# Will this change to a Trainium2 kernel pass its check?

The kernel runs 3 model parts in a row (wan, longf, mobilellm) on the 8 cores of one Trainium2 chip. It is written with Tile and Bass and kept as a source tree under src/, which a build step joins into one file. The check builds it, runs it in the instruction-level simulator with the race detector on, and compares the outputs with a reference. The source before the change passes.

## The change

~~~diff
--- a/src/schedule.py
+++ b/src/schedule.py
@@ -15,17 +15,20 @@
     at = [load.name for load in second].index("l_down0")
     return first + second[:at] + third[:1] + second[at:] + third[1:]
 def begin(kit):
-    sb, sync, act = kit.sb, kit.nc.sync, kit.nc.scalar
+    sb, sync, pool = kit.sb, kit.nc.sync, kit.nc.gpsimd
     with section(kit, "loads") as s:
         mod.load(kit, s)
         norm.load(kit, s, 0, sync, kit.pid_sp)
+        s.prefetch(2)
         norm.load(kit, s, 1, sync, kit.pid_sp)
         s.prefetch(4)
-        w_bias.load(kit, s, act)
-        consts.load(kit, s, act, kit.pid_act)
-        norm.load_rope(kit, s, act, kit.pid_act)
-        s.load("load_b", sb["mem"], [(sb["mem"][:], kit.ins["wan_mem"][:, :])], act)
-        s.prefetch(RING_SLOTS - 4)
+        w_bias.load(kit, s, pool)
+        consts.load(kit, s, pool, kit.pid_pool)
+        s.load("load_b", sb["mem"], [(sb["mem"][:], kit.ins["wan_mem"][:, :])], sync)
+        s.prefetch(RING_SLOTS - 6)
+def rope_loads(kit):
+    with section(kit, "rotary loads") as s:
+        norm.load_rope(kit, s, kit.nc.gpsimd, kit.pid_pool)
 def late_loads(kit):
     with section(kit, "late loads") as s:
         w_bias.load_late(kit, s, kit.nc.scalar)
@@ -35,6 +38,7 @@
     begin(kit)
     consts.build(kit)
     mod.first(kit)
+    rope_loads(kit)
     nc.scalar.preload_act_table_set(EXP_SET)
     norm.run(kit)
     norm.rope_tables(kit)
@@ -104,7 +108,7 @@
         kit.sb = Arena(ctx, nc, rows, wan.STAGES + longf.STAGES + mobilellm.STAGES)
         kit.ps = kit.sb.ps
         kit.sems = {name: tc.alloc_semaphore(name) for name in ("pe", "dve", "act", "pool", "sp", *GROUPS_OF_LOADS)}
-        kit.pid_sp, kit.pid_act = nc.sync.partition_id(), nc.scalar.partition_id()
+        kit.pid_sp, kit.pid_act, kit.pid_pool = nc.sync.partition_id(), nc.scalar.partition_id(), nc.gpsimd.partition_id()
         kit.stream = Stream(kit, join_loads(wan.loads(kit), longf.loads(kit), mobilellm.loads(kit)))
         wan_layer(kit)
         longf_layer(kit)
~~~

## Review

The diff moves loads in begin from the scalar queue to gpsimd and sync, splits prefetch counts and postpones norm.load_rope behind mod.first. Which order do the surrounding calls in src/schedule.py have?

~~~text
$ cat -n src/schedule.py | sed -n '1,75p'
1	from contextlib import ExitStack
2	from src.common import consts
3	from src.common.arena import RING_SLOTS, Arena
4	from src.common.base import EXP_SET, Kit
5	from src.common.exchange import collect, on_rank0
6	from src.common.lines import section
7	from src.common.stream import Stream
8	from src.longf import attention as l_attention, config as longf, enter as l_enter, rows as l_rows
9	from src.mobilellm import attention as m_attention, config as mobilellm, enter as m_enter, rows as m_rows
10	from src.wan import attention as w_attention, bias as w_bias, config as wan, cross, cross_output, ffn, mod, norm, output, qkv, query
11	from src.wan.tokens import own, rows_of
12	FIRST, LAST = wan.STAGES[0], mobilellm.STAGES[-1]
13	GROUPS_OF_LOADS = ("load_a", "load_x0", "load_x1", "load_b", "load_c", "load_d", "load_e", "load_f", "load_g", "load_h")
14	def join_loads(first, second, third):
15	    at = [load.name for load in second].index("l_down0")
16	    return first + second[:at] + third[:1] + second[at:] + third[1:]
17	def begin(kit):
18	    sb, sync, act = kit.sb, kit.nc.sync, kit.nc.scalar
19	    with section(kit, "loads") as s:
20	        mod.load(kit, s)
21	        norm.load(kit, s, 0, sync, kit.pid_sp)
22	        norm.load(kit, s, 1, sync, kit.pid_sp)
23	        s.prefetch(4)
24	        w_bias.load(kit, s, act)
25	        consts.load(kit, s, act, kit.pid_act)
26	        norm.load_rope(kit, s, act, kit.pid_act)
27	        s.load("load_b", sb["mem"], [(sb["mem"][:], kit.ins["wan_mem"][:, :])], act)
28	        s.prefetch(RING_SLOTS - 4)
29	def late_loads(kit):
30	    with section(kit, "late loads") as s:
31	        w_bias.load_late(kit, s, kit.nc.scalar)
32	        s.load("load_e", kit.sb["x_own"], own(kit.sb["x_own"], kit.ins["wan_x"], kit.pid_act), kit.nc.scalar)
33	def wan_layer(kit):
34	    nc = kit.nc
35	    begin(kit)
36	    consts.build(kit)
37	    mod.first(kit)
38	    nc.scalar.preload_act_table_set(EXP_SET)
39	    norm.run(kit)
40	    norm.rope_tables(kit)
41	    qkv.queries(kit)
42	    qkv.keys(kit)
43	    qkv.values(kit)
44	    qkv.turned_keys(kit)
45	    qkv.turned_queries(kit)
46	    late_loads(kit)
47	    w_attention.run(kit)
48	    mod.spread(kit)
49	    output.run(kit)
50	    query.run(kit)
51	    cross.run(kit)
52	    cross_output.run(kit)
53	    with section(kit, "longf loads") as s:
54	        l_enter.load(kit, s, nc.scalar)
55	    ffn.up(kit)
56	    ffn.send(kit, 0)
57	    ffn.keep_own(kit, 0)
58	    l_enter.vectors(kit)
59	    l_enter.hand_over(kit)
60	    ffn.send(kit, 1)
61	    ffn.keep_own(kit, 1)
62	def longf_layer(kit):
63	    nc, sb = kit.nc, kit.sb
64	    nc.scalar.preload_act_table_set(EXP_SET)
65	    l_attention.project(kit)
66	    halves = [sb["y0_lo"], sb["y0_hi"]]
67	    y0 = nc.dram_tensor("y0_whole", list(kit.outs[0].shape), wan.BF)
68	    collect(kit, y0[:, :], lambda r: rows_of(y0, halves, r))
69	    l_attention.attend(kit)
70	    with section(kit, "mobilellm loads") as s:
71	        m_enter.load(kit, s, nc.scalar)
72	    l_rows.output(kit)
73	    store_whole(kit, 0, y0, rows_of(y0, halves, 0))
74	    m_enter.tables(kit)
75	    l_rows.up(kit)
~~~

Line 35 runs begin, line 36 consts.build and line 40 norm.rope_tables; lines 23 and 28 sum to RING_SLOTS prefetches, and 2 + 4 + RING_SLOTS - 6 gives the same. What section, load and prefetch do is not shown. Line 6 imports section from src/common/lines.py: how does it order loads, count semaphores and place waits?

~~~text
$ cat -n src/common/lines.py | sed -n '1,75p'
1	from contextlib import contextmanager
2	class Line:
3	    def __init__(self, engine, sem):
4	        self.engine, self.sem, self.n = engine, sem, 0
5	    def did(self, inst, by=1):
6	        inst.then_inc(self.sem, by)
7	        self.n += by
8	        return self.n
9	    def after(self, line, n=None):
10	        self.engine.wait_ge(line.sem, line.n if n is None else n)
11	class Section:
12	    def __init__(self, kit):
13	        nc, sem = kit.nc, kit.sems
14	        self.kit, self.done, self.loaded, self.read, self.groups = kit, {}, {}, {}, {}
15	        self.pe, self.dve, self.act = Line(nc.tensor, sem["pe"]), Line(nc.vector, sem["dve"]), Line(nc.scalar, sem["act"])
16	        self.pool, self.sp = Line(nc.gpsimd, sem["pool"]), Line(nc.sync, sem["sp"])
17	    def finish(self, line, *tensors, n=None):
18	        self.done.setdefault((line.sem, line.n if n is None else n), []).extend(t[:] for t in tensors)
19	    def load(self, group, tensor, parts, engine=None):
20	        engine = engine or self.kit.nc.sync
21	        sem = self.kit.sems[group]
22	        entry = self.groups.setdefault(group, [sem, 0, []])
23	        for dst, src in parts:
24	            engine.dma_start(out=dst, in_=src).then_inc(sem, 16)
25	            entry[1] += 16
26	        entry[2].append(tensor)
27	    def weights(self, name, line=None):
28	        stream = self.kit.stream
29	        slot = stream.slot(name)
30	        if slot in self.loaded:
31	            (line or self.pe).engine.wait_ge(stream.sems[slot], self.loaded[slot])
32	        return stream.get(name)
33	    def drop(self, name, line=None, n=None):
34	        stream, line = self.kit.stream, line or self.pe
35	        n = line.n if n is None else n
36	        slot = stream.slot(name)
37	        self.read[slot] = (line, n)
38	        self.sp.after(line, n)
39	        count = stream.release_into(name, self.loaded.get(slot, 0))
40	        if count:
41	            self.loaded[slot] = count
42	    def prefetch(self, count):
43	        stream = self.kit.stream
44	        for _ in range(count):
45	            slot, n = stream.start_into()
46	            self.loaded[slot] = n
47	    def keep(self, *names):
48	        stream = self.kit.stream
49	        for name in names:
50	            self.read[stream.slot(name)] = (self.pe, self.pe.n)
51	    def close(self):
52	        stream = self.kit.stream
53	        for slot, (line, n) in self.read.items():
54	            if slot not in self.loaded:
55	                self.finish(line, stream.slots[slot], n=n)
56	        for line in (self.pe, self.dve, self.act, self.pool, self.sp):
57	            if line.n:
58	                self.done.setdefault((line.sem, line.n), [])
59	        for sem, n, tensors in self.groups.values():
60	            self.done.setdefault((sem, n), []).extend(t[:] for t in tensors)
61	        for slot, n in self.loaded.items():
62	            self.done.setdefault((stream.sems[slot], n), []).append(stream.slots[slot][:])
63	@contextmanager
64	def section(kit, name):
65	    s = Section(kit)
66	    with kit.tc.tile_critical(name=name, done=s.done):
67	        yield s
68	        s.close()
~~~

Section.load (lines 19-26) adds 16 per part to a group's own semaphore; the count starts at 0 in each Section, and close (59-60) publishes it as done. Whether two sections may share a group is open. Line 26 of src/schedule.py calls norm.load_rope: which groups and tiles do norm.load and load_rope use, and who reads them?

~~~text
$ cat -n src/wan/norm.py | sed -n '1,80p'
1	from src.common.base import ACT, ALU
2	from src.common.lines import section
3	from src.common.norms import moments, normalize, rsqrt, stats
4	from src.common.warm import warm
5	from src.wan import config as C
6	from src.wan.mod import apply_first
7	from src.wan.tokens import half
8	def load(kit, s, piece, engine, pid):
9	    x = kit.sb["x_half"]
10	    s.load(f"load_x{piece}", x, half(x, kit.ins["wan_x"], pid % 2, slice(2 * piece, 2 * piece + 2)), engine)
11	def load_rope(kit, s, engine, pid):
12	    for name in ("cos", "sin"):
13	        s.load("load_d", kit.sb[name], half(kit.sb[name], kit.ins[f"wan_{name}"], pid % 2), engine)
14	def run(kit):
15	    nc, sb = kit.nc, kit.sb
16	    with section(kit, "wan first norm") as s:
17	        pe, dve, act = s.pe, s.dve, s.act
18	        st = [sb["ln_stat"][:, 21 * i:21 * i + 21] for i in range(C.TILES)]
19	        normal, turned, emptied = {}, {}, {}
20	        def measure(i):
21	            for c in range(3):
22	                stats(s, sb["x_half"][:, i, :], st[i], c, 3)
23	            moments(s, st[i], 3)
24	            act.after(dve)
25	            rsqrt(s, st[i][:, 20:21], st[i][:, 19:20], "eps6")
26	        def divide(i, n):
27	            dve.after(act, n)
28	            x = sb["x_half"][:, i, :]
29	            normal[i] = normalize(s, x, x, st[i][:, 18:19], st[i][:, 20:21])
30	        def turn(b, k):
31	            j = 12 * b + k
32	            p = kit.bank16(j % 4)[:, 0:256]
33	            if j >= 4:
34	                pe.after(*emptied[j - 4])
35	            for a in range(2):
36	                i = 2 * b + a
37	                last = nc.tensor.transpose(p[:, a * 128:(a + 1) * 128], sb["x_half"][:, i, k * 128:(k + 1) * 128], sb["ident"][:])
38	            turned[j] = pe.did(last)
39	        def modulate(b, k):
40	            j = 12 * b + k
41	            p, out = kit.bank16(j % 4)[:, 0:256], sb[f"h_t{b}"][:, k, :]
42	            scale, shift = sb["mod"][:, 12 + k:13 + k], sb["mod"][:, k:k + 1]
43	            line = (act, dve)[k % 2]
44	            line.after(pe, turned[j])
45	            if line is dve:
46	                n = dve.did(nc.vector.tensor_scalar(out=out, in0=p, scalar1=scale, scalar2=shift, op0=ALU.mult, op1=ALU.add))
47	            else:
48	                n = act.did(nc.scalar.activation(out, p, ACT.Identity, scale=scale, bias=shift))
49	            emptied[j] = (line, n)
50	            if k >= C.KT - 2:
51	                s.finish(line, sb[f"h_t{b}"])
52	        measure(0)
53	        a0 = act.n
54	        measure(1)
55	        divide(0, a0)
56	        divide(1, act.n)
57	        warm(kit, s, 4, 8)
58	        ready = apply_first(kit, s, kit.bank(7)[:, 0:24])
59	        act.after(dve, ready)
60	        pe.after(dve, normal[1])
61	        for k in range(4):
62	            turn(0, k)
63	        measure(2)
64	        a2 = act.n
65	        for k in range(C.KT):
66	            modulate(0, k)
67	            if k + 4 < C.KT:
68	                turn(0, k + 4)
69	            if k == 5:
70	                measure(3)
71	                a3 = act.n
72	        divide(2, a2)
73	        divide(3, a3)
74	        pe.after(dve, normal[3])
75	        for k in range(C.KT):
76	            turn(1, k)
77	            if k >= 3:
78	                modulate(1, k - 3)
79	        for k in range(C.KT - 3, C.KT):
80	            modulate(1, k)
~~~

load_rope (lines 11-13) puts cos and sin in group load_d, and load puts x_half in load_x0 or load_x1; readers of cos and sin are not in those lines. Opening hazard: a group semaphore shared by two sections or two queues. Which loads use each group, which engine issues them, and who calls partition-dependent or prefetch code?

~~~text
$ grep -rnE 'load_[a-hx]|sb\["(cos|sin|mem)"\]|pid_|partition_id|start_into|"(cos|sin|mem)"|gpsimd' src
src/wan/norm.py:10:    s.load(f"load_x{piece}", x, half(x, kit.ins["wan_x"], pid % 2, slice(2 * piece, 2 * piece + 2)), engine)
src/wan/norm.py:12:    for name in ("cos", "sin"):
src/wan/norm.py:13:        s.load("load_d", kit.sb[name], half(kit.sb[name], kit.ins[f"wan_{name}"], pid % 2), engine)
src/wan/norm.py:88:            s.dve.did(nc.vector.tensor_copy(sb["cos2"][:, :, :, a], sb["cos"][:]))
src/wan/norm.py:89:            s.dve.did(nc.vector.tensor_scalar(out=sb["sin2"][:, :, :, a], in0=sb["sin"][:], scalar1=-1.0 if a == 0 else 1.0, scalar2=None, op0=ALU.mult))
src/wan/norm.py:90:        s.finish(s.dve, sb["cos"], sb["sin"], sb["cos2"], sb["sin2"])
src/wan/bias.py:5:    s.load("load_c", sb["brow_g"], [(sb["brow_g"][row:row + 1, col:col + 384], ins[f"wan_{name}"][:].unsqueeze(0)) for name, (row, col) in GROUPED.items()], engine)
src/wan/bias.py:7:        s.load("load_c", sb[name], [(sb[name][:], ins[f"wan_{src}"][:].partition_broadcast(128))], engine)
src/wan/bias.py:10:    s.load("load_e", sb["brow"], [(sb["brow"][32 * i:32 * i + 1, :], ins[f"wan_{name}"][:].unsqueeze(0)) for i, name in enumerate(WIDE)], engine)
src/wan/bias.py:11:    s.load("load_e", sb["g_cq"], [(sb["g_cq"][:], ins["wan_g_cqn"][:].partition_broadcast(128))], engine)
src/wan/config.py:24:    ("mem", [128, D], BF, "w_mod", "w_qkv"), ("mem_t", [128, KT, 128], BF, "w_qkv", "w_qkv"),
src/wan/config.py:31:    ("cos", [128, TILES, 64], BF, "w_mod", "w_ln"), ("sin", [128, TILES, 64], BF, "w_mod", "w_ln"),
src/wan/config.py:55:    ins, pid, out = kit.ins, kit.pid_sp, []
src/wan/mod.py:7:    s.load("load_a", sb["cond_rows"], [(sb["cond_rows"][:], ins["wan_cond"][:, :].rearrange("o (a b) -> (o a) b", b=128))], act)
src/wan/mod.py:9:    s.load("load_a", rows, [
src/wan/memkv.py:19:            last = nc.tensor.transpose(p[:, j * 128:(j + 1) * 128], sb["mem"][:, k * 128:(k + 1) * 128], sb["ident"][:])
src/wan/memkv.py:22:    s.finish(s.pe, sb["mem"])
src/mobilellm/config.py:24:    ins, group, out = kit.ins, kit.pid_sp % 6, []
src/mobilellm/rows.py:69:        zeroed = {j: s.pool.did(nc.gpsimd.memset(sb[f"m_part{j}"][:, :, 0:C.FIRST], 0.0)) for j in range(3)}
src/mobilellm/enter.py:6:    for name in ("cos", "sin"):
src/mobilellm/enter.py:7:        s.load("load_h", kit.sb[f"m_{name}"], [(kit.sb[f"m_{name}"][:], kit.ins[f"mobilellm_{name}"][:, :].rearrange("(i p) d -> p i d", p=128))], engine)
src/schedule.py:13:GROUPS_OF_LOADS = ("load_a", "load_x0", "load_x1", "load_b", "load_c", "load_d", "load_e", "load_f", "load_g", "load_h")
src/schedule.py:21:        norm.load(kit, s, 0, sync, kit.pid_sp)
src/schedule.py:22:        norm.load(kit, s, 1, sync, kit.pid_sp)
src/schedule.py:25:        consts.load(kit, s, act, kit.pid_act)
src/schedule.py:26:        norm.load_rope(kit, s, act, kit.pid_act)
src/schedule.py:27:        s.load("load_b", sb["mem"], [(sb["mem"][:], kit.ins["wan_mem"][:, :])], act)
src/schedule.py:32:        s.load("load_e", kit.sb["x_own"], own(kit.sb["x_own"], kit.ins["wan_x"], kit.pid_act), kit.nc.scalar)
src/schedule.py:38:    nc.scalar.preload_act_table_set(EXP_SET)
src/schedule.py:64:    nc.scalar.preload_act_table_set(EXP_SET)
src/schedule.py:82:    nc.scalar.preload_act_table_set(EXP_SET)
src/schedule.py:107:        kit.pid_sp, kit.pid_act = nc.sync.partition_id(), nc.scalar.partition_id()
src/common/lines.py:16:        self.pool, self.sp = Line(nc.gpsimd, sem["pool"]), Line(nc.sync, sem["sp"])
src/common/lines.py:45:            slot, n = stream.start_into()
src/common/stream.py:35:    def start_into(self):
src/common/consts.py:16:    s.load("load_c", kit.sb["pick"], [(kit.sb["pick"][:], table[ds(pid % 2, 1), :, :].rearrange("a r c -> (a r) c"))], engine)
src/common/consts.py:24:            done = s.pool.did(nc.gpsimd.affine_select(out=sb[name][:], in_=sb[name][:], pattern=[[-sign, 128]], compare_op=op, fill=fill, base=0, channel_multiplier=sign))
src/longf/config.py:21:    ins, pid, out = kit.ins, kit.pid_sp, []
src/longf/enter.py:6:    sb, ins, pid = kit.sb, kit.ins, kit.pid_act
src/longf/enter.py:12:    s.load("load_f", rows, parts, engine)
(43 lines in all)
~~~

load_d appears at norm.py line 13 and load_b in schedule.py line 27; load_c is filled by bias.py lines 5 and 7 and consts.py line 16. Prefetch goes through stream.start_into. Line 24 of src/common/consts.py uses gpsimd. What does consts.load use, and what does build do on gpsimd behind the moved loads?

~~~text
$ cat -n src/common/consts.py | sed -n '1,50p'
1	import numpy as np
2	from src.common.base import ALU, BF, F32, ds
3	from src.common.lines import section
4	ROWS = [
5	    ("ident", [128, 128], BF), ("ident_f", [128, 128], F32), ("ones_sq", [128, 128], BF),
6	    ("eps6", [128, 1], F32), ("eps5", [128, 1], F32), ("pick", [72, 9], F32), ("heat", [128, 512], BF), ("lower", [128, 128], BF), ("upper", [128, 128], BF),
7	]
8	NEG = -1e30
9	def pick_table():
10	    out = np.zeros((2, 8, 9, 9), np.float32)
11	    for t in range(2):
12	        out[t, t::2] = np.eye(9)
13	    return out.reshape(2, 72, 9)
14	def load(kit, s, engine, pid):
15	    table = kit.nc.inline_tensor(pick_table())
16	    s.load("load_c", kit.sb["pick"], [(kit.sb["pick"][:], table[ds(pid % 2, 1), :, :].rearrange("a r c -> (a r) c"))], engine)
17	def build(kit):
18	    nc, sb = kit.nc, kit.sb
19	    with section(kit, "constants") as s:
20	        fills = (("heat", 0.5), ("ident", 1.0), ("ident_f", 1.0), ("lower", 0.0), ("upper", 0.0), ("ones_sq", 1.0), ("eps6", 1e-6), ("eps5", 1e-5))
21	        filled = {name: s.dve.did(nc.vector.memset(sb[name][:], value)) for name, value in fills}
22	        for name, op, sign, fill in (("ident", ALU.is_equal, 1, 0.0), ("ident_f", ALU.is_equal, 1, 0.0), ("lower", ALU.is_ge, 1, NEG), ("upper", ALU.is_ge, -1, NEG)):
23	            s.pool.after(s.dve, filled[name])
24	            done = s.pool.did(nc.gpsimd.affine_select(out=sb[name][:], in_=sb[name][:], pattern=[[-sign, 128]], compare_op=op, fill=fill, base=0, channel_multiplier=sign))
25	            s.finish(s.pool, sb[name], n=done)
26	        for name in ("ones_sq", "heat", "eps6", "eps5"):
27	            s.finish(s.dve, sb[name], n=filled[name])
~~~

Line 16 puts pick in load_c on the engine passed in, and build's pool waits cover dve fills (23) and not load_c; the section entry and the stream stay open. Line 45 of lines.py calls stream.start_into: on which queue does it start slot loads, and does the order of starting matter?

~~~text
$ cat -n src/common/stream.py | sed -n '1,75p'
1	from src.common.arena import RING_SLOTS, SLOT_BYTES
2	class Load:
3	    def __init__(self, name, shape, parts):
4	        size = 2
5	        for d in shape:
6	            size *= d
7	        assert size <= SLOT_BYTES, (name, size)
8	        self.name, self.shape, self.parts = name, shape, parts
9	def block(name, src, shape):
10	    return Load(name, shape, lambda view: [(view, src)])
11	class Stream:
12	    def __init__(self, kit, loads):
13	        self.nc, self.slots, self.loads = kit.nc, kit.sb.ring, loads
14	        self.at = {load.name: i for i, load in enumerate(loads)}
15	        assert len(self.at) == len(loads)
16	        self.issued, self.released = 0, 0
17	        self.sems = [kit.tc.alloc_semaphore(f"slot{i}") for i in range(RING_SLOTS)]
18	    def view(self, i):
19	        load = self.loads[i]
20	        n = 1
21	        for d in load.shape:
22	            n *= d
23	        flat = self.slots[i % RING_SLOTS][:, 0:n]
24	        dims = " ".join(f"d{j}" for j in range(len(load.shape)))
25	        return flat.rearrange(f"p ({dims}) -> p {dims}", **{f"d{j}": d for j, d in enumerate(load.shape)})
26	    def issue(self, count=0):
27	        i = self.issued
28	        for dst, src in self.loads[i].parts(self.view(i)):
29	            self.nc.sync.dma_start(out=dst, in_=src).then_inc(self.sems[i % RING_SLOTS], 16)
30	            count += 16
31	        self.issued += 1
32	        return count
33	    def slot(self, name):
34	        return self.at[name] % RING_SLOTS
35	    def start_into(self):
36	        assert self.issued < RING_SLOTS
37	        return self.issued, self.issue()
38	    def release_into(self, name, count):
39	        assert self.at[name] == self.released, (name, self.loads[self.released].name)
40	        self.released += 1
41	        return self.issue(count) if self.issued < len(self.loads) else 0
42	    def get(self, name):
43	        i = self.at[name]
44	        assert self.released <= i < self.issued, (name, i, self.released, self.issued)
45	        return self.view(i)
~~~

Lines 27-36 of stream.py start slots on sync in order, asserting issued stays below RING_SLOTS, so 2 + 4 + (RING_SLOTS - 6) needs that constant at 6 or more. Lines 64-68 of lines.py use tile_critical. Where is its definition in lib/concourse?

~~~text
$ grep -rnE 'tile_critical|def (affine_select|partition_id|partition_broadcast|preload_act_table_set)|class .*Critical|critical_done|sw_dge|swdge' lib/concourse
(library or docs, not printed)
~~~

Line 849 of lib/concourse/tile_rust.pyi defines tile_critical, and lines 823 and 829 touch on a tile_critical body and on a gpsimd DMA with then_inc. The slot-count bound stays open until RING_SLOTS is read. What does tile_critical promise about done and gpsimd DMA?

~~~text
$ cat -n lib/concourse/tile_rust.pyi | sed -n '815,894p'
(library or docs, not printed)
~~~

The stub shows parameters no_gpsimd_drain and done on tile_critical but no rules for them. The open hazards are a section boundary that resets or waits on shared counts, a gpsimd DMA with then_inc in flight at it, and rope_loads writing cos and sin. What do pages under docs say of done, drains, resets and gpsimd DMA in a section?

~~~text
$ grep -rnE 'done=|gpsimd_drain|tile_critical.*(gpsimd|GpSimd|reset|semaphore|wait|zero)|(GpSimd|gpsimd|SWDGE|software).*(then_inc|DMA.*(semaphore|queue|wait|section|port|race|descriptor))' docs
(library or docs, not printed)
~~~

The hits point to docs/trainium-docs/programming-models/02-tile.md lines 118-180 and engines/05-dma-engines.md: what may change a semaphore that a kernel attaches to a software GpSimd DMA is restricted (line 180 of the latter), and values in done are relative to section entry. Still open: RING_SLOTS, hidden users of load_c and load_d, SBUF set aside for gpsimd descriptors. Which src lines set these?

~~~text
$ grep -rnE 'RING_SLOTS =|SLOT_BYTES =|dynamic_dma|scratch|swdge|f"load_|load_g|sems\[|kit\.sems|alloc_sbuf|alloc_psum|Bacc\(|Bass\(|TileContext\(|s\.pool|STAGES =|def (half|own|first|load|load_late)\(|dma_reset|sem_clear|drain' src
src/wan/tokens.py:4:def half(dst, src, t, tiles=slice(0, 4)):
src/wan/tokens.py:12:def own(dst, src, pid):
src/wan/norm.py:8:def load(kit, s, piece, engine, pid):
src/wan/norm.py:10:    s.load(f"load_x{piece}", x, half(x, kit.ins["wan_x"], pid % 2, slice(2 * piece, 2 * piece + 2)), engine)
src/wan/bias.py:3:def load(kit, s, engine):
src/wan/bias.py:8:def load_late(kit, s, engine):
src/wan/config.py:16:STAGES = ["w_mod", "w_ln", "w_qkv", "w_attn", "w_mix", "w_o", "w_cq", "w_cross", "w_co", "w_up", "w_down", "w_out"]
src/wan/mod.py:5:def load(kit, s):
src/wan/mod.py:22:def first(kit):
src/wan/ffn.py:20:        def half(m, t):
src/mobilellm/config.py:7:STAGES = ["m_in", "m_qkv", "m_attn", "m_o", "m_up", "m_down", "m_out"]
src/mobilellm/rows.py:69:        zeroed = {j: s.pool.did(nc.gpsimd.memset(sb[f"m_part{j}"][:, :, 0:C.FIRST], 0.0)) for j in range(3)}
src/mobilellm/rows.py:83:            s.finish(s.pool, sb[f"m_part{j}"], n=zeroed[j])
src/mobilellm/enter.py:5:def load(kit, s, engine):
src/schedule.py:13:GROUPS_OF_LOADS = ("load_a", "load_x0", "load_x1", "load_b", "load_c", "load_d", "load_e", "load_f", "load_g", "load_h")
src/schedule.py:106:        kit.sems = {name: tc.alloc_semaphore(name) for name in ("pe", "dve", "act", "pool", "sp", *GROUPS_OF_LOADS)}
src/common/arena.py:3:RING_SLOTS, SLOT_BYTES = 18, 6144
src/common/arena.py:43:            nc.alloc_sbuf_tensor_at(f"ring{i}", [128, SLOT_BYTES // 2], BF, offset=base + i * SLOT_BYTES)
src/common/arena.py:48:            name: nc.alloc_sbuf_tensor_at(name, list(shape), dtype, offset=above + offset)
src/common/lines.py:13:        nc, sem = kit.nc, kit.sems
src/common/lines.py:19:    def load(self, group, tensor, parts, engine=None):
src/common/lines.py:21:        sem = self.kit.sems[group]
src/common/lines.py:31:            (line or self.pe).engine.wait_ge(stream.sems[slot], self.loaded[slot])
src/common/lines.py:62:            self.done.setdefault((stream.sems[slot], n), []).append(stream.slots[slot][:])
src/common/stream.py:29:            self.nc.sync.dma_start(out=dst, in_=src).then_inc(self.sems[i % RING_SLOTS], 16)
src/common/consts.py:14:def load(kit, s, engine, pid):
src/common/consts.py:23:            s.pool.after(s.dve, filled[name])
src/common/consts.py:24:            done = s.pool.did(nc.gpsimd.affine_select(out=sb[name][:], in_=sb[name][:], pattern=[[-sign, 128]], compare_op=op, fill=fill, base=0, channel_multiplier=sign))
src/common/consts.py:25:            s.finish(s.pool, sb[name], n=done)
src/common/exchange.py:8:        inc = cc.remote_dma_broadcast_einops(dst, src, remote_sem=cc.sems[0], **word)
src/common/exchange.py:9:        cc.wait_inc(cc.sems[0], inc, acquire=[dst])
src/common/exchange.py:20:                cc.remote_dma(dst, src, remote_sem=cc.sems[0], pid=peer.peer_pid, routing_id=peer.peer_routing_id, dma_engine_mask=peer.peer_dma_mask)
src/common/exchange.py:21:        cc.wait_inc(cc.sems[0], 16 * len(pairs), acquire=outs)
src/common/exchange.py:34:                cc.remote_dma(dst, src, remote_sem=cc.sems[0], **to_rank0(arm))
src/common/exchange.py:37:                cc.wait_inc(cc.sems[0], arrivals_at_rank0() * len(parts(1)), acquire=[whole])
src/longf/config.py:6:STAGES = ["l_in", "l_qkv", "l_attn", "l_o", "l_up", "l_down", "l_out"]
src/longf/enter.py:5:def load(kit, s, engine):
src/longf/enter.py:32:        s.load("load_g", res, [(res[40 * t:40 * t + 40, :], y0[64 * t:64 * t + 40, :]) for t in range(2)], nc.scalar)
src/build.py:158:def load(name):
~~~

RING_SLOTS is 18 (arena.py line 3), so the prefetch counts 2, 4 and 12 stay in bounds. load_g is used at longf/enter.py line 32, and neither load_c nor load_d shows another user. Arena lines 43 and 48 place SBUF by offset. Are cos and sin alone in their bytes?

~~~text
$ cat -n src/common/arena.py | sed -n '1,60p'
1	from src.common.base import BF, F32, U8, nbytes
2	ARENA_BYTES = 206 * 1024
3	RING_SLOTS, SLOT_BYTES = 18, 6144
4	PAD = 64
5	FAR = 5
6	def round_up(n):
7	    return (n + PAD - 1) // PAD * PAD
8	def plan(rows, stages, base):
9	    for far in range(FAR, 0, -1):
10	        out = place(rows, stages, base, far)
11	        if not isinstance(out, str):
12	            return out
13	    raise AssertionError(out)
14	def place(rows, stages, base, far):
15	    at = {s: i for i, s in enumerate(stages)}
16	    size_of = lambda r: round_up(nbytes(r[1], r[2]))
17	    life = lambda r: at[r[4]] - at[r[3]] + 1
18	    todo = sorted(rows, key=lambda r: (life(r) < len(stages), -life(r) * size_of(r), r[0]))
19	    placed, out = [], {}
20	    for name, shape, dtype, first, last in todo:
21	        lo, hi, size = at[first], at[last], round_up(nbytes(shape, dtype))
22	        assert lo <= hi and name not in out, name
23	        best = None
24	        for offset in sorted({0, *(o + s for o, s, _, _ in placed), *(o - size for o, _, _, _ in placed)}):
25	            if offset < 0 or offset + size > base:
26	                continue
27	            gap = far
28	            for o, s, a, b in placed:
29	                if o < offset + size and offset < o + s:
30	                    gap = min(gap, a - hi if a > hi else lo - b)
31	            if gap > 0 and (best is None or gap > best[0]):
32	                best = (gap, offset)
33	        if not best:
34	            return f"{name}: no {size} bytes at {first}..{last}"
35	        placed.append((best[1], size, lo, hi))
36	        out[name] = (best[1], shape, dtype)
37	    return out
38	class Arena:
39	    def __init__(self, ctx, nc, rows, stages):
40	        region = ctx.enter_context(nc.sbuf_tensor("arena", [128, ARENA_BYTES], U8))
41	        base = nc.lookup_mloc(region).addr
42	        self.ring = [
43	            nc.alloc_sbuf_tensor_at(f"ring{i}", [128, SLOT_BYTES // 2], BF, offset=base + i * SLOT_BYTES)
44	            for i in range(RING_SLOTS)
45	        ]
46	        above = base + RING_SLOTS * SLOT_BYTES
47	        self.of = {
48	            name: nc.alloc_sbuf_tensor_at(name, list(shape), dtype, offset=above + offset)
49	            for name, (offset, shape, dtype) in plan(rows, stages, ARENA_BYTES - RING_SLOTS * SLOT_BYTES).items()
50	        }
51	        self.ps = [ctx.enter_context(nc.psum_tensor(f"ps{i}", [128, 1024], F32)) for i in range(4)]
52	    def __getitem__(self, name):
53	        return self.of[name]
~~~

Arena lines 27-33 let two tiles share bytes only if their stages are disjoint; cos and sin live from w_mod (config.py line 31), the first stage, so a later write shares with no earlier tile. Open: gpsimd DMA rules of a section in 02-tile.md. What do entry waits, done counts and item 8 require?

~~~text
$ cat -n docs/trainium-docs/programming-models/02-tile.md | sed -n '118,180p'
(library or docs, not printed)
~~~

Lines 118-180 of 02-tile.md say that with done the ordering is split between Tile and the kernel and that listed values are relative to section entry; item 8 restricts the semaphore of a gpsimd DMA, and item 4 says that Tile leaves such a DMA unordered against a later ring REBASE. bias.py 5, 7, consts.py 16 and norm.py 13 show load_c and load_d. Does the changed kernel pass, with the REBASE and descriptor space unread?

## Verdict

1. The change moves w_bias.load, pick, cos and sin from scalar to gpsimd, mem to sync, splits prefetch into 2, 4 and 12, and puts the cos and sin loads after mod.first.
2. Slots: stream.py 27-37 issues them in order on sync. 2 + 4 + (18 - 6) = 18 = RING_SLOTS (arena.py 3), so the assertion of line 36 holds. Section.load and prefetch (lines.py 19-26, 42-46) add no wait: closed.
3. Semaphores: by 05-dma-engines.md line 180, one that a kernel attaches to a gpsimd DMA may, from its first counted change until its release, be changed only by software DMAs of one queue_num and by inc_swdge_sem naming that queue. load_c is filled by bias.py 5 and 7 and consts.py 16, all through the engine passed in, now gpsimd. load_d is filled at norm.py 13, also on gpsimd. mem keeps load_b (schedule.py 27). load_late uses load_e. Closed.
4. Late cos and sin: before and now lines.py 59-60 list them under load_d, so Tile adds the wait to their readers, norm.py 88-89, and schedule.py 40 traces those later. They live from w_mod (config.py 31), the first of STAGES; arena.py 27-33 refuses shared bytes at overlapping stages: closed.
5. Engine order: consts.build's gpsimd waits (consts.py 23) are on DVE memsets that wait for no load there: closed.
6. Open: gpsimd descriptor space and a ring REBASE with a gpsimd DMA in flight were not read. These weigh most; likely harmless. Outcome: passes.

Forecast: passes.

## The check

~~~text
tile_stack_wan_longf_mobilellm.py: 34 modules, 1929 lines
Relative error of output 0 in the simulator: 2.560e-03
Relative error of output 1 in the simulator: 4.773e-03
Relative error of output 2 in the simulator: 6.002e-03
1 passed
~~~

## What the pass rests on

The check passed with three outputs within 6.1e-03. The choice on which safety seems to rest most is that load_c (bias.py 5, 7 and consts.py 16) moved as a whole to gpsimd. The earlier grep pointed to 05-dma-engines.md lines 174-195. What goes wrong there if another queue also raises such a semaphore?

~~~text
$ cat -n docs/trainium-docs/engines/05-dma-engines.md | sed -n '168,202p'
(library or docs, not printed)
~~~

How the simulator enforces the rule must be known too for a forecast. Under lib/concourse the earlier grep listed bass_interp.py with SWDGE state. Which lines there raise when the Pool count and the semaphore value disagree?

~~~text
$ grep -rnE 'SemaphoreRace|swdge.*(sem|count)|sem.*swdge|Pool'"'"'s (own )?count|software.DGE|counted' lib/concourse/bass_interp.py
(library or docs, not printed)
~~~

The schedule line for consts.load and bias.py lines 5 and 7 share a semaphore. How many DMAs does w_bias.load put on load_c, and in which order?

~~~text
$ cat -n src/wan/bias.py | sed -n '1,20p'
1	GROUPED = {"b_q": (0, 0), "b_k": (0, 384), "b_v": (32, 0), "b_ck": (32, 384), "b_cv": (64, 0)}
2	WIDE = ("b_o", "b_cq", "b_co", "b_down")
3	def load(kit, s, engine):
4	    sb, ins = kit.sb, kit.ins
5	    s.load("load_c", sb["brow_g"], [(sb["brow_g"][row:row + 1, col:col + 384], ins[f"wan_{name}"][:].unsqueeze(0)) for name, (row, col) in GROUPED.items()], engine)
6	    for name, src in (("g_k", "g_kn"), ("g_ck", "g_ckn"), ("g_q", "g_qn")):
7	        s.load("load_c", sb[name], [(sb[name][:], ins[f"wan_{src}"][:].partition_broadcast(128))], engine)
8	def load_late(kit, s, engine):
9	    sb, ins = kit.sb, kit.ins
10	    s.load("load_e", sb["brow"], [(sb["brow"][32 * i:32 * i + 1, :], ins[f"wan_{name}"][:].unsqueeze(0)) for i, name in enumerate(WIDE)], engine)
11	    s.load("load_e", sb["g_cq"], [(sb["g_cq"][:], ins["wan_g_cqn"][:].partition_broadcast(128))], engine)
12	def bias_row(kit, psum, name, lo=0, n=384):
13	    if name in GROUPED:
14	        row, col = GROUPED[name]
15	        rhs = kit.sb["brow_g"][row:row + 1, col + lo:col + lo + n]
16	    else:
17	        row = 32 * WIDE.index(name)
18	        rhs = kit.sb["brow"][row:row + 1, lo:lo + n]
19	    kit.nc.tensor.matmul(psum, lhsT=kit.sb["ones_sq"][row:row + 1, :], rhs=rhs, start=True, stop=False)
~~~

05-dma-engines.md lines 180-189 say a stray increment from a scalar-queue DMA is refused by the simulator; bias.py lists five rows and three broadcasts on load_c. bass_interp.py gave no line that raises. Where under lib/concourse is the refusal of a stray change described, and under what name?

~~~text
$ grep -rnE 'stray|SemaphoreRace|inc_swdge_sem|(software-DGE|SWDGE|swdge).*(stray|increment|refus)' lib/concourse
(library or docs, not printed)
~~~

The grep named SemaphoreRace in race_detector.pyi line 42 and a semaphore RuntimeError in timeline_sim.py line 193, but showed no line that raises for a stray increment. The pick table at consts.py 16 is a load_c part with a call of its own in src/schedule.py, so it can go back to the scalar queue alone by a change of that line. Does that mixed semaphore stop the run?

The safety rests on load_c being raised by gpsimd DMAs alone: bias.py lines 5 and 7 and consts.py line 16 moved together. By 05-dma-engines.md, for a semaphore that a kernel attaches itself, Pool keeps a sum of what its own software DMAs add to it, without looking at the hardware value. Leaving the pick load on scalar, as before the change, adds 16 to load_c that Pool does not count, while the total that done lists stays right. The documented rule says the simulator refuses such a stray increment, so the build should likely succeed and the run should stop with a semaphore error.

~~~diff
--- a/src/schedule.py
+++ b/src/schedule.py
@@ -23,7 +23,7 @@
         norm.load(kit, s, 1, sync, kit.pid_sp)
         s.prefetch(4)
         w_bias.load(kit, s, pool)
-        consts.load(kit, s, pool, kit.pid_pool)
+        consts.load(kit, s, kit.nc.scalar, kit.pid_act)
         s.load("load_b", sb["mem"], [(sb["mem"][:], kit.ins["wan_mem"][:, :])], sync)
         s.prefetch(RING_SLOTS - 6)
 def rope_loads(kit):
~~~

The build should pass and the simulated run should stop with an error on semaphore load_c, naming a stray increment by a DMA of the scalar queue beside gpsimd DMAs; likely a RuntimeError rather than a RaceCondition or wrong values.

~~~text
tile_stack_wan_longf_mobilellm.py: 34 modules, 1929 lines
E   concourse.bass_interp.WorkerFailure: Worker process crashed during simulation: 1 (exit code 1), 2 (exit code 1), 3 (exit code 1), 4 (exit code 1), 5 (exit code 1), 6 (exit code 1), 7 (exit code 1), 8 (exit code 1)
E   Worker 1 raised RuntimeError: Attempt to update semaphore #110 load_c but it's being used by a software dma
E   (The other workers' errors are in this exception's `raised`, and on stderr.)
1 failed
~~~

## Why

In the changed kernel all loads on load_c (src/wan/bias.py lines 5 and 7, and pick at src/common/consts.py line 16) are issued on gpsimd, and the check passed. The deciding point is that no DMA of another queue raises load_c beside them: with pick alone put back on scalar, the simulated run failed, and worker 1 raised a RuntimeError about an attempt to update load_c while a software dma used it. That run isolates the queue of pick. No run isolates the later cos and sin loads on load_d, the move of mem to sync, or the prefetch split of 2, 4 and 12.

Across these versions, load_c held with its loads all on scalar or all on gpsimd, and failed with pick on scalar beside the bias loads on gpsimd.

Read before the verdict: src/schedule.py:1-75, src/common/lines.py:1-75, src/wan/norm.py:1-80, src/common/consts.py:1-50, src/common/stream.py:1-75, lib/concourse/tile_rust.pyi:815-894, src/common/arena.py:1-60, docs/trainium-docs/programming-models/02-tile.md:118-180.
